# Will this change to a Trainium2 kernel pass its check?

The kernel runs 3 model parts in a row (wan, longf, mobilellm) on the 8 cores of one Trainium2 chip. It is written with Tile and Bass and kept as a source tree under src/, which a build step joins into one file. The check builds it, runs it in the instruction-level simulator with the race detector on, and compares the outputs with a reference. The source before the change passes.

## The change

~~~diff
--- a/src/common/order.py
+++ b/src/common/order.py
@@ -5,10 +5,12 @@
 def chain(*stages):
     for s in stages:
         yield from s
-def first(n, stage):
-    for _ in range(n):
-        next(stage, None)
-        yield
+def play(*steps):
+    for stage, n in steps:
+        if n is None:
+            drain(stage)
+        for _ in range(n or 0):
+            next(stage, None)
 def along(main, *lanes):
     owed = [0.0] * len(lanes)
     for step, _ in enumerate(main):
--- a/src/common/residual.py
+++ b/src/common/residual.py
@@ -1,20 +1,22 @@
 LAG = 3
 def share_and_add(ctx, name, part_buf, recv_buf, chunks, product, finish, ahead, add):
-    net, lines, sent = ctx.net, ctx.net.pair_lines(chunks), []
+    net, lines, sent, late = ctx.net, ctx.net.pair_lines(chunks), [], None
+    def send(c, ps):
+        part, recv = ctx.arena.next(part_buf), ctx.arena.next(recv_buf)
+        finish(c, part, ps)
+        sent.append((recv, net.swap(f"{name}.{c}", recv, part, lines[c])))
+        ahead(c, part)
     def join(c):
         recv, t = sent[c]
         net.land(t, ctx.nc.vector)
         add(c, recv)
         net.retire(f"{name}.{c}", ctx.nc.vector)
-    for c in range(chunks):
-        part, recv = ctx.arena.next(part_buf), ctx.arena.next(recv_buf)
-        finish(c, part, product(c))
-        sent.append((recv, net.swap(f"{name}.{c}", recv, part, lines[c])))
-        ahead(c, part)
-        if c >= LAG:
-            join(c - LAG)
-        yield
-    for c in range(max(0, chunks - LAG), chunks):
-        join(c)
+    for c in range(chunks + 1 + LAG):
+        ps = product(c) if c < chunks else None
+        if late is not None:
+            send(c - 1, late)
+        late = ps
+        if c > LAG:
+            join(c - LAG - 1)
         yield
 
--- a/src/wan/attention.py
+++ b/src/wan/attention.py
@@ -4,7 +4,7 @@
 from src.common.types import F32
 from src.common.vectors import wide
 from src.wan.config import HEADS, T
-S, TR, AV = (4, 6), (3,), (2,)
+S, TR, AV = (4, 6), (3,), (1, 2)
 def attend(ctx, keys, values, mix):
     nc, a, vec = ctx.nc, ctx.arena, ctx.vecs["wan"]
     q, rq, ps, p, pT, st, out = a["qT"], a["rq"], {}, {}, {}, {}, {}
@@ -27,7 +27,10 @@
         if j == 0:
             out[g] = ctx.banks.take(AV, (128, 4, 128), F32)
         accumulate(nc, out[g][:, j, :], [(v[:, 128 * i:128 * i + 128], pT[u][:, b, :]) for b, v in enumerate(values)])
+    def keep(u):
+        t, i = divmod(u, HEADS)
         if i in (3, 5):
-            nc.vector.tensor_add(mix[t][:, 4 * g:4 * g + j + 1, :], out[g][:, 0:j + 1, :], wide(vec.col("b_v", 4 * g, j + 1), 128))
-    yield from pipeline(2 * HEADS, (0, scores), (1, weights), (2, turn), (3, sums))
+            g, n = i // 4, i % 4 + 1
+            nc.vector.tensor_add(mix[t][:, 4 * g:4 * g + n, :], out[g][:, 0:n, :], wide(vec.col("b_v", 4 * g, n), 128))
+    yield from pipeline(2 * HEADS, (0, scores), (1, weights), (2, turn), (3, sums), (4, keep))
 
--- a/src/wan/cross.py
+++ b/src/wan/cross.py
@@ -4,26 +4,35 @@
 from src.common.tables import LN_EXP
 from src.common.types import ACT, ALU, AXIS, F32
 from src.common.vectors import wide
-from src.wan.config import KT
-from src.wan.proj import query_scale, row_sums
+from src.wan.config import HEADS, KT
+from src.wan.proj import query_scale
 S, TR, AV, ACC = (4, 5, 6, 7), (3,), (2,), (0, 1)
 def queries(ctx, t, xb, cq, stat, stat_in):
     nc, a, vec = ctx.nc, ctx.arena, ctx.vecs["wan"]
-    sq = a.next("csq")
-    for g, n in ((0, 4), (1, 2)):
-        ps = ctx.banks.take(ACC, (128, n, 128), F32)
+    sq, ps = a.next("csq"), {}
+    def products(g, n):
+        ps[g] = ctx.banks.take(ACC, (128, n, 128), F32)
         for j in range(n):
             i = 4 * g + j
             w = ctx.stream.get(f"w_cq.{i // 3}", shape=(12, 384))
             at = 128 * (i % 3)
-            accumulate(nc, ps[:, j, :], [(w[:, k, at:at + 128], xb[:, k, :]) for k in range(KT)])
-            if j == 1 and g == 0:
-                yield
+            accumulate(nc, ps[g][:, j, :], [(w[:, k, at:at + 128], xb[:, k, :]) for k in range(KT)])
+    def keep(g, n):
         rows = slice(4 * g, 4 * g + n)
-        nc.vector.tensor_add(cq[:, rows, :], ps[:], wide(vec.col("b_cq", 4 * g, n), 128))
+        nc.vector.tensor_add(cq[:, rows, :], ps[g][:], wide(vec.col("b_cq", 4 * g, n), 128))
         nc.scalar.activation(sq[:, rows, :], cq[:, rows, :], ACT.Square)
-        yield
-    ctx.sums[t] = row_sums(ctx, ACC, f"cq{t}", sq, stat, stat_in, [slice(0, 128)])
+    products(0, 4)
+    yield
+    products(1, 2)
+    keep(0, 4)
+    yield
+    keep(1, 2)
+    yield
+    ps = ctx.banks.take(ACC, (128, 1), F32)
+    accumulate(nc, ps[:], [(sq[:, i, :], ctx.consts.ones[:, 0:1]) for i in range(HEADS)])
+    yield
+    nc.vector.tensor_copy(stat[:], ps[:])
+    ctx.sums[t] = ctx.net.swap(f"cq{t}", stat_in, stat)
     yield
 def attend(ctx, t, cq, stat, stat_in, rc, mix):
     nc, a, vec = ctx.nc, ctx.arena, ctx.vecs["wan"]
@@ -32,9 +41,12 @@
         ps[u], st[u] = ctx.banks.take(S, (128, 2, 256), F32), a.next("st")
         for j in range(2):
             nc.tensor.matmul(ps[u][:, j, :], cq[:, 2 * u + j, :], ck[:, 2 * u + j, :], start=True, stop=True)
+    yield
+    for u in range(3):
         nc.vector.tensor_reduce(st[u][:, 0:2], ps[u][:], axis=AXIS.X, op=ALU.max, negate=True)
     yield
     query_scale(ctx, f"cq{t}", ctx.sums[t], stat, stat_in, rc)
+    yield
     def weights(u):
         p[u] = a.next("p")
         nc.vector.tensor_scalar(st[u][:, 2:4], st[u][:, 0:2], rc[:], None, op0=ALU.mult)
@@ -55,8 +67,9 @@
         for j in range(2):
             i = 2 * u + j
             accumulate(nc, out[g][:, i - 4 * g, :], [(cv[:, b, 128 * i:128 * i + 128], pT[u][:, 2 * j + b, :]) for b in range(2)])
+    def keep(u):
         if u:
-            n = 4 if u == 1 else 2
+            g, n = u // 2, 4 if u == 1 else 2
             nc.vector.tensor_add(mix[:, 4 * g:4 * g + n, :], out[g][:, 0:n, :], wide(vec.col("b_cv", 4 * g, n), 128))
-    yield from pipeline(3, (0, weights), (1, turn), (2, sums))
+    yield from pipeline(3, (0, weights), (1, turn), (2, sums), (2, keep))
 
--- a/src/wan/ffn.py
+++ b/src/wan/ffn.py
@@ -13,8 +13,8 @@
     h = a["h2T"]
     ps = ctx.banks.take((3,), (128, 128), F32)
     column_sums(ctx, ps[:], [xb[:, k, :] for k in range(KT)])
+    yield
     nc.scalar.mul(mean[:], ps[:], 1.0 / D)
-    yield
     for c in range(3):
         rows = slice(4 * c, 4 * c + 4)
         nc.vector.tensor_sub(cen[:, rows, :], res[:, rows, :], mean[:].unsqueeze(1).broadcast_to([128, 4, 128]))
@@ -22,6 +22,7 @@
     yield
     ps = ctx.banks.take((3,), (128, 128), F32)
     column_sums(ctx, ps[:], [sq[:, k, :] for k in range(KT)])
+    yield
     rsqrt(ctx, rstd[:], ps[:], D, EPS)
     yield
     for c in range(3):
@@ -29,7 +30,7 @@
         nc.vector.tensor_mul(cen[:, rows, :], cen[:, rows, :], rstd[:].unsqueeze(1).broadcast_to([128, 4, 128]))
         for k in range(4 * c, 4 * c + 4):
             nc.vector.tensor_scalar(h[:, t, k, :], cen[:, k, :], a["mod_plus"][:, 1, k:k + 1], mod(ctx, 3, k), op0=ALU.mult, op1=ALU.add)
-    yield
+        yield
 def up(ctx, tiles, t=None):
     nc, vec, hid, h = ctx.nc, ctx.vecs["wan"], ctx.arena["hid"], ctx.arena["h2T"]
     for m in tiles:
--- a/src/wan/layer.py
+++ b/src/wan/layer.py
@@ -1,4 +1,4 @@
-from src.common.order import along, chain, drain
+from src.common.order import drain, play
 from src.wan import attention, cross, ffn, ln1, mod, proj, reduce, source, start
 from src.wan.config import HEADS, T
 from src.wan.proj import TURN
@@ -8,8 +8,9 @@
     ctx.stream.ahead(3)
     start.source_vectors(ctx)
     start.vectors(ctx)
+    ctx.stream.ahead(4)
     start.memory_rows(ctx)
-    ctx.stream.ahead(6)
+    ctx.stream.ahead(3)
     start.more_vectors(ctx)
     fetch_more()
     ctx.consts.cast()
@@ -27,8 +28,6 @@
     sent = mod.post(ctx)
     start.products(ctx)
     start.source_products(ctx)
-    drain(start.memory(ctx), source.project(ctx))
-    ctx.source_sent = source.send(ctx)
     start.rotary(ctx)
     ln1.residual(ctx, 1, res[1])
     mod.land(ctx, sent)
@@ -67,6 +66,10 @@
     ctx.q_sums = proj.row_sums(ctx, TURN, "q", sq, a["qstat"], a["qstat_in"], [slice(0, 128), slice(128, 256)])
     ctx.arrivals = [*ctx.net.forward(ctx.k_sent), *ctx.net.forward(ctx.v_sent)]
     yield
+def source_positions(ctx):
+    yield from start.memory(ctx)
+    yield from source.project(ctx)
+    ctx.source_sent = source.send(ctx)
 def before_attention(ctx, res):
     proj.query_scale(ctx, "q", ctx.q_sums, ctx.arena["qstat"], ctx.arena["qstat_in"], ctx.arena["rq"])
     ctx.vecs["wan"].turn(TURN)
@@ -80,30 +83,32 @@
     a, net, nc = ctx.arena, ctx.net, ctx.nc
     ctx.k_in, ctx.v_in, ctx.sums = [a.next("k_in") for _ in range(3)], [a.next("v_in") for _ in range(3)], {}
     res = begin(ctx, fetch_more)
-    k = keys(ctx)
-    for _ in range(HEADS + 2):
-        next(k)
-    drain(along(values(ctx), (k, 0, 1)), queries(ctx))
-    drain(before_attention(ctx, res), prepare)
-    ctx.stream.hold(net, ctx.arrivals[-1])
+    k, v, pieces = keys(ctx), values(ctx), before_attention(ctx, res)
+    play((k, HEADS + 2), (v, 2), (k, None), (v, None), (queries(ctx), None), (source_positions(ctx), None), (pieces, None), (prepare, None))
     for t in ctx.arrivals:
         net.land(t, nc.tensor)
     k_tiles = [a["k_own"], *ctx.k_in]
     v_rows = [v[:, t, :] for v in (a["v_own"], *ctx.v_in) for t in range(2)]
     mix, xb, cq, stat, stat_in, rc = ([a.next(n) for _ in range(2)] for n in ("mixT", "xb", "cqT", "cstat", "cstat_in", "rc"))
+    look = attention.attend(ctx, k_tiles, v_rows, mix)
     out = [reduce.attention_out(ctx, t, "w_o", mix[t], res[t], xb[t], 2, "in_o") for t in range(2)]
     query = [cross.queries(ctx, t, xb[t], cq[t], stat[t], stat_in[t]) for t in range(2)]
-    drain(along(attention.attend(ctx, k_tiles, v_rows, mix), (out[0], 9, 1)))
+    play((look, 10), (out[0], 1), (look, 1), (out[0], 1), (look, 1), (out[0], 1), (look, 1), (out[0], 1), (look, 1),
+         (out[0], 1), (look, 1), (out[0], 1), (look, None), (out[0], 1), (query[0], 1))
     for name in ("k_near", "k_far", "k_hop", "v_near", "v_far", "v_hop"):
         net.retire(name, nc.tensor)
     mix2, xb2 = [a.next("mixT") for _ in range(2)], [a.next("xb") for _ in range(2)]
     seek = [cross.attend(ctx, t, cq[t], stat[t], stat_in[t], rc[t], mix2[t]) for t in range(2)]
     out2 = [reduce.attention_out(ctx, t, "w_co", mix2[t], res[t], xb2[t], None, "in_co") for t in range(2)]
-    drain(query[0], along(seek[0], (chain(reduce.add_bias(ctx, res[0], 2), out[1]), 0, 1)))
-    drain(along(out2[0], (chain(query[1], reduce.add_bias(ctx, res[1], 2)), 2, 1)))
-    drain(along(seek[1], (ffn.norm(ctx, 0, res[0], xb2[0]), 0, 1)))
-    drain(along(out2[1], (ffn.up(ctx, range(0, 9), 0), 2, 1.5)))
-    drain(along(ffn.norm(ctx, 1, res[1], xb2[1]), (reduce.add_bias(ctx, res[0], 1), 0, 1)), ffn.up(ctx, range(0, 9), 1),
-          reduce.add_bias(ctx, res[1], 1), ffn.up(ctx, range(9, 18)))
+    norm = [ffn.norm(ctx, t, res[t], xb2[t]) for t in range(2)]
+    play((query[0], 1), (out[1], 1), (query[0], 2), (out[1], 1), (query[0], 1), (out[1], 1), (seek[0], 1), (out[1], 1), (seek[0], 3),
+         (out[1], 1), (seek[0], 1), (out[1], 1), (seek[0], 1), (out[1], 1), (query[1], 1), (seek[0], 1), (query[1], 2), (seek[0], 1),
+         (reduce.add_bias(ctx, res[0], 2), None), (out2[0], 1), (query[1], 1), (out2[0], 1), (query[1], 1), (out2[0], 1), (seek[1], 1), (out2[0], 1),
+         (seek[1], 3), (out2[0], 1), (seek[1], 1), (out2[0], 1), (seek[1], 1), (out2[0], 1), (norm[0], 1), (seek[1], 1), (norm[0], 1),
+         (seek[1], 1), (reduce.add_bias(ctx, res[1], 2), None), (out2[1], 1), (norm[0], 2), (out2[1], 1), (norm[0], 1), (out2[1], 1), (norm[0], 1), (out2[1], 1),
+         (norm[0], 1))
+    up = [ffn.up(ctx, range(18), t) for t in range(2)]
+    play((up[0], 3), (out2[1], 1), (up[0], 1), (out2[1], 1), (up[0], 1), (out2[1], 1), (norm[1], 1), (up[0], 1), (norm[1], 1),
+         (reduce.add_bias(ctx, res[0], 1), None), (up[0], 1), (norm[1], 1), (up[0], 1), (norm[1], None), (up[0], None), (reduce.add_bias(ctx, res[1], 1), None), (up[1], None))
     drain(ffn.down(ctx, res, half_done))
 
--- a/src/wan/plan.py
+++ b/src/wan/plan.py
@@ -10,23 +10,23 @@
         Buf("b_vrows", (16, 128), BF16, s, s), Buf("b_vcols", (128, 16), F32, s, s),
         Buf("e_vrows", (24, 128), BF16, s, "w_mod"), Buf("e_vcols", (128, 24), F32, s, "w_q"),
         Buf("w_vrows", (96, 128), BF16, s, "w_mem"), Buf("w_vcols", (128, 96), F32, s, "w_down"),
-        Buf("s_vrows", (8, 128), BF16, s, "w_mod"), Buf("s_vcols", (128, 8), F32, s, "w_mod"),
-        Buf("bg", (128, 12), F32, s, "w_q"), Buf("gg", (128, 2), F32, s, "w_mod"), Buf("bg_source", (128, 2), F32, s, "w_mod"),
+        Buf("s_vrows", (8, 128), BF16, s, "w_mod"), Buf("s_vcols", (128, 8), F32, s, "w_mem"),
+        Buf("bg", (128, 12), F32, s, "w_q"), Buf("gg", (128, 2), F32, s, "w_mem"), Buf("bg_source", (128, 2), F32, s, "w_mem"),
         Buf("mod_own", (128, 9), F32, s, "w_mod"), Buf("mod_rows", (9, 128), F32, s, "w_mod"),
         Buf("mods_rows", (72, 128), F32, s, "w_mod"), Buf("mods", (128, 72), F32, s, "w_down"),
         Buf("mod_plus", (128, 2, KT), F32, s, "w_up"), Buf("mod_bias", (128, 3, KT), F32, s, "w_down"),
         Buf("x_rows", (128, 2, 1536), BF16, s, "w_mod"), Buf("n_rows", (128, 2, 1536), BF16, s, "w_mod"),
         Buf("bn", (128, 2, 3, 6), F32, s, s), Buf("mv", (128, 2, 2), F32, s, s),
         Buf("nT", (128, 2, KT, 128), BF16, s, "w_mod"),
-        Buf("mem_rows", (128, 2, 1536), BF16, s, "w_mod"), Buf("memT", (128, KT, MEM), BF16, s, "w_mod"),
-        Buf("ck_part", (128, 2, MEM), BF16, s, "w_q"), Buf("cv_part", (128, 2, 192), BF16, s, "w_q"),
-        Buf("ck_sq", (128, 2, MEM), BF16, s, "w_mod"), Buf("ck_sum", (1, MEM), F32, s, "w_q"), Buf("ck_sums", (8, MEM), F32, s, "w_mem"),
+        Buf("mem_rows", (128, 2, 1536), BF16, s, "w_mem"), Buf("memT", (128, KT, MEM), BF16, "w_q", "w_mem"),
+        Buf("ck_part", (128, 2, MEM), BF16, "w_mem", "w_mem"), Buf("cv_part", (128, 2, 192), BF16, "w_mem", "w_mem"),
+        Buf("ck_sq", (128, 2, MEM), BF16, "w_mem", "w_mem"), Buf("ck_sum", (1, MEM), F32, "w_mem", "w_mem"), Buf("ck_sums", (8, MEM), F32, s, "w_mem"),
         Buf("xres", (128, KT, 128), F32, s, "w_down", copies=2),
         Buf("hT", (128, 2, KT, 128), BF16, "w_mod", "w_q"),
         Buf("cs_rows", (128, 2, 2, 64), BF16, s, "w_mod"), Buf("cs_twice", (128, 2, 2, 128), BF16, s, "w_mod"),
         Buf("cosT", (128, T), F32, s, "w_q"), Buf("sinT", (128, T), F32, s, "w_q"),
-        Buf("xg", (128, 2, T), BF16, "w_kv", "w_mem", copies=3), Buf("sq", (128, 6, T), BF16, "w_kv", "w_mem", copies=2),
-        Buf("t1", (128, 2, T), F32, "w_kv", "w_mem", copies=2), Buf("t3", (128, 2, T), F32, "w_kv", "w_mem", copies=3),
+        Buf("xg", (128, 2, T), BF16, "w_kv", "w_q", copies=2), Buf("sq", (128, 6, T), BF16, "w_kv", "w_q"),
+        Buf("t1", (128, 2, T), F32, "w_kv", "w_q", copies=2), Buf("t3", (128, 2, T), F32, "w_kv", "w_kv", copies=3),
         Buf("kstat", (128, T), F32, "w_kv", "w_q"), Buf("kstat_in", (128, T), F32, s, "w_kv"),
         Buf("rk", (128, T), F32, "w_kv", "w_mem", copies=2),
         Buf("qstat", (128, 2), F32, s, "w_down"), Buf("qstat_in", (128, 2), F32, s, "w_down"), Buf("rq", (128, 2), F32, s, "w_down"),
@@ -60,11 +60,11 @@
         out.append(Load(f"{w}.{c}", ((0, 128, (12, n)), None, tall(ins["wan_" + w], slice(384 * c, 384 * c + n)))))
     for c in range(3):
         tall12("w_mod", c)
-    out.append(Load("w_ckv", ((0, 128, (12, 192)), None, tall(ins["wan_w_ck"], slice(0, 192))),
-                    ((12 * 192, 128, (12, 192)), None, tall(ins["wan_w_cv"], slice(0, 192)))))
     for w in ("w_k", "w_v", "w_q"):
         for c in range(2):
             tall12(w, c)
+    out.append(Load("w_ckv", ((0, 128, (12, 192)), None, tall(ins["wan_w_ck"], slice(0, 192))),
+                    ((12 * 192, 128, (12, 192)), None, tall(ins["wan_w_cv"], slice(0, 192)))))
     for w in ("w_o", "w_cq", "w_co"):
         for c in range(2):
             if w == "w_cq":
~~~

## Review

The diff rewrites share_and_add in src/common/residual.py so that each chunk's product is issued just before the previous chunk is finished and sent, in the same step. Which callers hand in product, finish, ahead and add, and where are the order helpers along, chain, drain, first and pipeline used?

~~~text
$ grep -rnE 'share_and_add|import .*(along|chain|drain|first|pipeline|play)|first\(|attention_out|def (pipeline|along|drain)|add_bias|row_sums|source_sent|hold\(' src
src/wan/proj.py:46:def row_sums(ctx, ring, name, sq, stat, stat_in, tokens):
src/wan/reduce.py:2:from src.common.residual import share_and_add
src/wan/reduce.py:7:def attention_out(ctx, t, weight, mix, res, xb, scale, recv):
src/wan/reduce.py:27:    yield from share_and_add(ctx, f"{weight}{t}", "part", recv, 3, product, finish, ahead, add)
src/wan/reduce.py:28:def add_bias(ctx, res, row):
src/wan/cross.py:2:from src.common.order import pipeline
src/wan/cross.py:8:from src.wan.proj import query_scale, row_sums
src/wan/cross.py:26:    ctx.sums[t] = row_sums(ctx, ACC, f"cq{t}", sq, stat, stat_in, [slice(0, 128)])
src/wan/layer.py:1:from src.common.order import along, chain, drain
src/wan/layer.py:31:    ctx.source_sent = source.send(ctx)
src/wan/layer.py:67:    ctx.q_sums = proj.row_sums(ctx, TURN, "q", sq, a["qstat"], a["qstat_in"], [slice(0, 128), slice(128, 256)])
src/wan/layer.py:74:    yield from source.finish(ctx, ctx.source_sent)
src/wan/layer.py:78:        yield from reduce.add_bias(ctx, r, 0)
src/wan/layer.py:88:    ctx.stream.hold(net, ctx.arrivals[-1])
src/wan/layer.py:94:    out = [reduce.attention_out(ctx, t, "w_o", mix[t], res[t], xb[t], 2, "in_o") for t in range(2)]
src/wan/layer.py:101:    out2 = [reduce.attention_out(ctx, t, "w_co", mix2[t], res[t], xb2[t], None, "in_co") for t in range(2)]
src/wan/layer.py:102:    drain(query[0], along(seek[0], (chain(reduce.add_bias(ctx, res[0], 2), out[1]), 0, 1)))
src/wan/layer.py:103:    drain(along(out2[0], (chain(query[1], reduce.add_bias(ctx, res[1], 2)), 2, 1)))
src/wan/layer.py:106:    drain(along(ffn.norm(ctx, 1, res[1], xb2[1]), (reduce.add_bias(ctx, res[0], 1), 0, 1)), ffn.up(ctx, range(0, 9), 1),
src/wan/layer.py:107:          reduce.add_bias(ctx, res[1], 1), ffn.up(ctx, range(9, 18)))
src/wan/attention.py:2:from src.common.order import pipeline
src/wan/ffn.py:3:from src.common.residual import share_and_add
src/wan/ffn.py:76:    yield from share_and_add(ctx, "w_down", "part", "in_down", 6, product, finish, ahead, add)
src/mobilellm/layer.py:2:from src.common.order import drain
src/mobilellm/layer.py:34:    x1 = sublayer.attention_out(ctx, mix)
src/mobilellm/sublayer.py:3:from src.common.order import drain
src/mobilellm/sublayer.py:4:from src.common.residual import share_and_add
src/mobilellm/sublayer.py:11:def attention_out(ctx, mix):
src/mobilellm/sublayer.py:26:    drain(share_and_add(ctx, "m_o", "m_part", "m_in_o", 3, product, _finish(ctx), ahead, add))
src/mobilellm/sublayer.py:69:    drain(share_and_add(ctx, "m_down", "m_part", "m_in_d", 3, product, _finish(ctx), ahead, add))
src/mobilellm/attention.py:2:from src.common.order import pipeline
src/schedule.py:5:from src.common.order import chain, drain
src/common/stream.py:26:    def hold(self, net, t):
src/common/order.py:1:def drain(*stages):
src/common/order.py:8:def first(n, stage):
src/common/order.py:12:def along(main, *lanes):
src/common/order.py:24:def pipeline(n, *steps):
src/common/residual.py:2:def share_and_add(ctx, name, part_buf, recv_buf, chunks, product, finish, ahead, add):
src/longf/layer.py:1:from src.common.order import drain
src/longf/layer.py:18:    x1 = sublayer.attention_out(ctx, ctx.arena["l_mix"])
(45 lines in all)
~~~

The printed lines of the result name four callers: src/wan/reduce.py line 27 with 3 chunks, src/wan/ffn.py line 76 with 6, and src/mobilellm/sublayer.py lines 26 and 69; they also show hold at src/common/stream.py line 26. In src/wan/reduce.py, which PSUM ring does product take, and what do finish, ahead and add read and write?

~~~text
$ cat -n src/wan/reduce.py | sed -n '1,40p'
1	from src.common.matmul import accumulate
2	from src.common.residual import share_and_add
3	from src.common.types import F32
4	from src.common.vectors import wide
5	from src.wan.mod import mod
6	ACC = (0, 1)
7	def attention_out(ctx, t, weight, mix, res, xb, scale, recv):
8	    nc, xa = ctx.nc, {}
9	    def product(c):
10	        ps = ctx.banks.take(ACC, (128, 4, 128), F32)
11	        for j in range(4):
12	            m = 4 * c + j
13	            w, at = ctx.stream.get(f"{weight}.{m // 6}", shape=(6, 768)), 128 * (m % 6)
14	            accumulate(nc, ps[:, j, :], [(w[:, i, at:at + 128], mix[:, i, :]) for i in range(6)])
15	        return ps
16	    def finish(c, part, ps):
17	        if scale is None:
18	            nc.scalar.copy(part[:], ps[:])
19	        else:
20	            nc.vector.tensor_mul(part[:], ps[:], wide(mod(ctx, scale, 4 * c, 4), 128))
21	    def ahead(c, part):
22	        xa[c] = ctx.arena.next("xa")
23	        nc.gpsimd.tensor_add(xa[c][:], res[:, 4 * c:4 * c + 4, :], part[:])
24	    def add(c, got):
25	        nc.vector.tensor_add(xb[:, 4 * c:4 * c + 4, :], xa[c][:], got[:])
26	        nc.gpsimd.tensor_add(res[:, 4 * c:4 * c + 4, :], xa[c][:], got[:])
27	    yield from share_and_add(ctx, f"{weight}{t}", "part", recv, 3, product, finish, ahead, add)
28	def add_bias(ctx, res, row):
29	    nc, bias = ctx.nc, ctx.arena["mod_bias"]
30	    for c in range(3):
31	        rows = res[:, 4 * c:4 * c + 4, :]
32	        nc.gpsimd.tensor_add(rows, rows, wide(bias[:, row, 4 * c:4 * c + 4], 128))
33	    yield
~~~

In src/wan/reduce.py lines 6 to 15 product takes banks (0, 1) and reads weight with stream.get, lines 17 to 20 read the bank later, and xa and part come from ctx.arena. The diff lets src/wan/attention.py take (1, 2). How do banks.take and arena.next in src/common/arena.py choose a slot and order its reuse?

~~~text
$ cat -n src/common/arena.py | sed -n '1,80p'
1	from dataclasses import dataclass
2	from concourse import bass, mybir
3	BANK = 2048
4	LIMIT = 212_800
5	@dataclass(frozen=True)
6	class Buf:
7	    name: str
8	    shape: tuple
9	    dtype: object
10	    first: str
11	    last: str
12	    copies: int = 1
13	    @property
14	    def slot_bytes(self):
15	        n = 1
16	        for d in self.shape[1:]:
17	            n *= d
18	        return -(-n * mybir.dt.size(self.dtype) // 32) * 32
19	    @property
20	    def bytes(self):
21	        return self.slot_bytes * self.copies
22	def place(bufs, stages):
23	    at = {s: i for i, s in enumerate(stages)}
24	    span = {b.name: (at[b.first], at[b.last]) for b in bufs}
25	    placed = {}
26	    for b in sorted(bufs, key=lambda b: -b.bytes * (1 + span[b.name][1] - span[b.name][0])):
27	        lo, hi = span[b.name]
28	        assert lo <= hi, b.name
29	        taken = sorted((placed[o.name], placed[o.name] + o.bytes) for o in bufs
30	                       if o.name in placed and span[o.name][0] <= hi and lo <= span[o.name][1])
31	        off = 0
32	        for a, z in taken:
33	            if off + b.bytes <= a:
34	                break
35	            off = max(off, z)
36	        assert off + b.bytes <= LIMIT, f"SBUF plan: no room for {b.name}"
37	        placed[b.name] = off
38	    return placed
39	class Arena:
40	    def __init__(self, pool, bufs, stages):
41	        self.pool, self.bufs = pool, {b.name: b for b in bufs}
42	        assert len(self.bufs) == len(bufs), "two buffers of one name"
43	        self.offsets, self.made, self.turn = place(bufs, stages), {}, {}
44	    def __getitem__(self, name):
45	        if name not in self.made:
46	            self.made[name] = self.next(name)
47	        return self.made[name]
48	    def next(self, name):
49	        b = self.bufs[name]
50	        turn = self.turn[name] = self.turn.get(name, -1) + 1
51	        off = self.offsets[name] + b.slot_bytes * (turn % b.copies)
52	        return self.pool.tile(list(b.shape), b.dtype, name=f"{name}_{turn}", offset=off)
53	class Banks:
54	    def __init__(self, pool):
55	        self.pool, self.turn, self.count = pool, {}, 0
56	    def take(self, ring, shape, dtype):
57	        turn = self.turn[ring] = self.turn.get(ring, -1) + 1
58	        self.count += 1
59	        bank = ring[turn % len(ring)]
60	        return self.pool.tile(list(shape), dtype, name=f"ps{self.count}", offset=bank * BANK)
~~~

In src/common/arena.py lines 22 to 38 buffers may share bytes when their stage spans are disjoint, and lines 48 to 60 allocate a pool tile at a fixed offset, so emission order decides. Hazards: a bank or slot retaken before its last reader is emitted, and spans shortened too far. In which order does src/wan/layer.py emit memory, source, keys, values and queries?

~~~text
$ cat -n src/wan/layer.py | sed -n '5,84p'
5	def begin(ctx, fetch_more):
6	    a = ctx.arena
7	    start.inputs(ctx)
8	    ctx.stream.ahead(3)
9	    start.source_vectors(ctx)
10	    start.vectors(ctx)
11	    start.memory_rows(ctx)
12	    ctx.stream.ahead(6)
13	    start.more_vectors(ctx)
14	    fetch_more()
15	    ctx.consts.cast()
16	    mod.activate(ctx)
17	    for t in range(2):
18	        ln1.stats(ctx, t)
19	    mod.condition(ctx)
20	    part = mod.own_part(ctx)
21	    for t in range(2):
22	        ln1.normalize(ctx, t)
23	        next(part)
24	    res = [a.next("xres") for _ in range(2)]
25	    ln1.residual(ctx, 0, res[0])
26	    drain(part)
27	    sent = mod.post(ctx)
28	    start.products(ctx)
29	    start.source_products(ctx)
30	    drain(start.memory(ctx), source.project(ctx))
31	    ctx.source_sent = source.send(ctx)
32	    start.rotary(ctx)
33	    ln1.residual(ctx, 1, res[1])
34	    mod.land(ctx, sent)
35	    ln1.modulate(ctx)
36	    return res
37	def keys(ctx):
38	    a, nc, vec = ctx.arena, ctx.nc, ctx.vecs["early"]
39	    sq, sums = a.next("sq"), []
40	    def done(j, xg):
41	        t3 = a.next("t3")
42	        proj.rope(ctx, xg, lambda t1, t2: nc.vector.tensor_add(t3[:], t1[:], t2[:]))
43	        sums.append(t3)
44	    yield from proj.heads(ctx, "w_k", lambda k: a["hT"][:, :, k, :], lambda i: vec.col("g_kn", i), lambda i: a["bg"][:, 6 + i:7 + i],
45	                          lambda i: vec.col("b_k", i), sq, done)
46	    t = proj.post_key_sums(ctx, "kstat", sq, "kstat", "kstat_in")
47	    yield
48	    rk = a.next("rk")
49	    proj.key_scale(ctx, "kstat", t, "kstat", "kstat_in", rk)
50	    wide = rk[:].unsqueeze(1).broadcast_to([128, 2, T])
51	    for j in range(3):
52	        nc.vector.tensor_mul(a["k_own"][:, 2 * j:2 * j + 2, :], sums[j][:], wide)
53	    ctx.k_sent = ctx.net.gather("k", *ctx.k_in, a["k_own"])
54	    yield
55	def values(ctx):
56	    a = ctx.arena
57	    yield from proj.values(ctx, "w_v", lambda t, k: a["hT"][:, t, k, :], a["v_own"])
58	    ctx.v_sent = ctx.net.gather("v", *ctx.v_in, a["v_own"])
59	    yield
60	def queries(ctx):
61	    a, nc, vec = ctx.arena, ctx.nc, ctx.vecs["early"]
62	    sq = a.next("sq")
63	    def done(j, xg):
64	        proj.rope(ctx, xg, lambda t1, t2: nc.vector.tensor_add(a["qT"][:, 2 * j:2 * j + 2, :], t1[:], t2[:]))
65	    yield from proj.heads(ctx, "w_q", lambda k: a["hT"][:, :, k, :], lambda i: vec.col("g_qn", i), lambda i: a["bg"][:, i:i + 1],
66	                          lambda i: vec.col("b_q", i), sq, done)
67	    ctx.q_sums = proj.row_sums(ctx, TURN, "q", sq, a["qstat"], a["qstat_in"], [slice(0, 128), slice(128, 256)])
68	    ctx.arrivals = [*ctx.net.forward(ctx.k_sent), *ctx.net.forward(ctx.v_sent)]
69	    yield
70	def before_attention(ctx, res):
71	    proj.query_scale(ctx, "q", ctx.q_sums, ctx.arena["qstat"], ctx.arena["qstat_in"], ctx.arena["rq"])
72	    ctx.vecs["wan"].turn(TURN)
73	    yield
74	    yield from source.finish(ctx, ctx.source_sent)
75	    ctx.net.retire("source", ctx.nc.vector)
76	    mod.biases(ctx)
77	    for r in res:
78	        yield from reduce.add_bias(ctx, r, 0)
79	def run(ctx, fetch_more, prepare, half_done):
80	    a, net, nc = ctx.arena, ctx.net, ctx.nc
81	    ctx.k_in, ctx.v_in, ctx.sums = [a.next("k_in") for _ in range(3)], [a.next("v_in") for _ in range(3)], {}
82	    res = begin(ctx, fetch_more)
83	    k = keys(ctx)
84	    for _ in range(HEADS + 2):
~~~

src/wan/layer.py lines 27 to 35 emit memory and source before keys, and the diff moves source_positions behind queries, next to shortened spans in src/wan/plan.py. Bank hazard: attention sums on (1, 2) beside products on (0, 1) interleaved by play. How does src/common/order.py's pipeline order its steps and count its yields, so that the play counts can be worked through?

~~~text
$ cat -n src/common/order.py | sed -n '1,32p'
1	def drain(*stages):
2	    for s in stages:
3	        for _ in s:
4	            pass
5	def chain(*stages):
6	    for s in stages:
7	        yield from s
8	def first(n, stage):
9	    for _ in range(n):
10	        next(stage, None)
11	        yield
12	def along(main, *lanes):
13	    owed = [0.0] * len(lanes)
14	    for step, _ in enumerate(main):
15	        for n, (stage, first, rate) in enumerate(lanes):
16	            if step >= first:
17	                owed[n] += rate
18	            while owed[n] >= 1.0:
19	                owed[n] -= 1.0
20	                next(stage, None)
21	        yield
22	    for stage, _, _ in lanes:
23	        yield from stage
24	def pipeline(n, *steps):
25	    for i in range(n + max(skew for skew, _ in steps)):
26	        for skew, work in steps:
27	            if 0 <= i - skew < n:
28	                work(i - skew)
29	        yield
~~~

The order of pipeline's steps comes from src/common/order.py; the counts in play decide which attention sums precede which product. In src/wan/attention.py, which heads does each step u stand for, when does sums take a bank of AV, and where were the old reads of that bank?

~~~text
$ cat -n src/wan/attention.py | sed -n '1,36p'
1	from src.common.matmul import accumulate
2	from src.common.order import pipeline
3	from src.common.softmax import divide, exponents, flip
4	from src.common.types import F32
5	from src.common.vectors import wide
6	from src.wan.config import HEADS, T
7	S, TR, AV = (4, 6), (3,), (2,)
8	def attend(ctx, keys, values, mix):
9	    nc, a, vec = ctx.nc, ctx.arena, ctx.vecs["wan"]
10	    q, rq, ps, p, pT, st, out = a["qT"], a["rq"], {}, {}, {}, {}, {}
11	    def scores(u):
12	        t, i = divmod(u, HEADS)
13	        ps[u] = ctx.banks.take(S, (128, 1024), F32)
14	        for b, k in enumerate(keys):
15	            nc.tensor.matmul(ps[u][:, T * b:T * b + T], q[:, i, 128 * t:128 * t + 128], k[:, i, :], start=True, stop=True)
16	    def weights(u):
17	        t = u // HEADS
18	        p[u], st[u] = a.next("p"), a.next("st")
19	        exponents(ctx, ps[u][:], p[u][:], st[u], rq[:, t:t + 1])
20	    def turn(u):
21	        divide(ctx, p[u][:], st[u])
22	        pT[u] = a.next("pT")
23	        flip(ctx, TR, p[u][:], [(128 * b, 128) for b in range(8)], pT[u][:], nc.vector.tensor_copy if u % 3 == 2 else nc.scalar.copy)
24	    def sums(u):
25	        t, i = divmod(u, HEADS)
26	        g, j = divmod(i, 4)
27	        if j == 0:
28	            out[g] = ctx.banks.take(AV, (128, 4, 128), F32)
29	        accumulate(nc, out[g][:, j, :], [(v[:, 128 * i:128 * i + 128], pT[u][:, b, :]) for b, v in enumerate(values)])
30	        if i in (3, 5):
31	            nc.vector.tensor_add(mix[t][:, 4 * g:4 * g + j + 1, :], out[g][:, 0:j + 1, :], wide(vec.col("b_v", 4 * g, j + 1), 128))
32	    yield from pipeline(2 * HEADS, (0, scores), (1, weights), (2, turn), (3, sums))
~~~

pipeline runs steps in listed order, one yield per index, so look step i emits sums(i-3), then keep(i-4). Bank 1 of AV is retaken at i=9 for u=6 and read by keep(9) at i=13, while products 0 and 1, after i=9 and i=10, take both banks of ACC. How does src set up the pools that decide such an overlap?

~~~text
$ grep -rnE 'tile_pool|TilePool|TileContext|Banks\(|Arena\(|Stream\(|STAGES|stages|ACC = |ACC, |\(0, 1\), \(|HEADS =|HEADS,.*=|banks\.take' src
src/main.py:9:def tile_stack_wan_longf_mobilellm_kernel(tc: tile.TileContext, ins: dict, outs: list) -> None:
src/main.py:10:    with tc.tile_pool(name="arena", bufs=1) as sbuf, tc.tile_pool(name="banks", bufs=1, space=bass.MemoryType.PSUM) as psum:
src/wan/proj.py:5:ACC, TURN = (0, 1, 2, 3), (4, 5, 6, 7)
src/wan/proj.py:11:        ps = ctx.banks.take(ACC, (128, T), F32)
src/wan/proj.py:29:    ps = ctx.banks.take(TURN, (128, 2, T), F32)
src/wan/proj.py:36:    ps = ctx.banks.take(ACC, (128, T), F32)
src/wan/proj.py:48:    ps = ctx.banks.take(ring, (128, len(tokens)), F32)
src/wan/proj.py:64:            ps = ctx.banks.take(ACC, (128, 384), F32)
src/wan/reduce.py:6:ACC = (0, 1)
src/wan/reduce.py:10:        ps = ctx.banks.take(ACC, (128, 4, 128), F32)
src/wan/cross.py:9:S, TR, AV, ACC = (4, 5, 6, 7), (3,), (2,), (0, 1)
src/wan/cross.py:14:        ps = ctx.banks.take(ACC, (128, n, 128), F32)
src/wan/cross.py:26:    ctx.sums[t] = row_sums(ctx, ACC, f"cq{t}", sq, stat, stat_in, [slice(0, 128)])
src/wan/cross.py:32:        ps[u], st[u] = ctx.banks.take(S, (128, 2, 256), F32), a.next("st")
src/wan/cross.py:54:            out[g] = ctx.banks.take(AV, (128, 4, 128), F32)
src/wan/config.py:4:HEADS, HD = 6, 128
src/wan/output.py:8:            ps = ctx.banks.take((4, 5, 6, 7), (128, 6, 128), BF16)
src/wan/source.py:6:ACC = (0, 1, 2, 3)
src/wan/source.py:13:        ps = ctx.banks.take(ACC, (128, MEM), F32)
src/wan/source.py:18:    ps = ctx.banks.take(ACC, (1, MEM), F32)
src/wan/source.py:22:        ps = ctx.banks.take(ACC, (128, COLS), F32)
src/wan/source.py:44:    ps = ctx.banks.take((3,), (128, MEM), F32)
src/wan/plan.py:5:STAGES = ["w_start", "w_mod", "w_kv", "w_q", "w_mem", "w_att", "w_cross", "w_ln2", "w_up", "w_down", "w_out"]
src/wan/mod.py:9:    ps = ctx.banks.take(RING, (128, 12), BF16)
src/wan/mod.py:19:    cond, ps = a["condT"], ctx.banks.take((0,), (128, 9), F32)
src/wan/mod.py:27:    ps = ctx.banks.take((1,), (9, 128), F32)
src/wan/mod.py:37:    ps = ctx.banks.take((1,), (128, 72), F32)
src/wan/attention.py:13:        ps[u] = ctx.banks.take(S, (128, 1024), F32)
src/wan/attention.py:28:            out[g] = ctx.banks.take(AV, (128, 4, 128), F32)
src/wan/ffn.py:9:ACC = (0, 1, 2, 3, 4, 5, 6, 7)
src/wan/ffn.py:14:    ps = ctx.banks.take((3,), (128, 128), F32)
src/wan/ffn.py:23:    ps = ctx.banks.take((3,), (128, 128), F32)
src/wan/ffn.py:40:            ps = ctx.banks.take(ACC, (128, T), F32)
src/wan/ffn.py:44:            ps = ctx.banks.take(ACC, (128, 128), F32)
src/wan/ffn.py:55:        ps = ctx.banks.take(ACC, (128, 2, T), F32)
src/mobilellm/handover.py:15:    ps = ctx.banks.take((0, 1), (128, T), F32)
src/mobilellm/config.py:4:HEADS, KV, HD, RATIO = 9, 3, 64, 3
src/mobilellm/plan.py:5:STAGES = ["m_in", "m_qkv", "m_att", "m_o", "m_norm", "m_ff", "m_down", "m_out"]
src/mobilellm/sublayer.py:17:        ps = ctx.banks.take(RING, (T, 384), F32)
src/mobilellm/sublayer.py:35:        ps = ctx.banks.take((4, 5), (128, m, T), BF16)
(83 lines in all)
~~~

src/main.py line 10 builds both pools with bufs=1, and reduce.py's (0, 1) meets attention's new (1, 2) in bank 1. The diff's ffn.norm also yields after its sums in bank 3, which cross.py's TR shares. Where does the library decide the release of a tile whose offset a later tile takes while the older is still used?

~~~text
$ grep -rnE 'overlap|[Dd]eadlock|def (tile|release|_release|alloc)\b|released|program order|reorder|in-order|in order' lib/concourse/tile.py
(library or docs, not printed)
~~~

The grep pointed in lib/concourse/tile.py to line 93, on a slot state whose scheduling would deadlock, line 596, a flag for overlaps, and line 1581, where tile is defined. From the grep's line 1581, what does tile do with an offset argument when an older tile holds the same bytes: wait, release, or refuse?

~~~text
$ cat -n lib/concourse/tile.py | sed -n '1581,1660p'
(library or docs, not printed)
~~~

Lines 1581 to 1660 of lib/concourse/tile.py did not show it: this tile has no offset argument and only wraps a one-slot pool. src/common/arena.py lines 52 and 60 pass offset to a pool's tile. Which pages of docs state how tiles at one pool offset are ordered, and when the older tile counts as free?

~~~text
$ grep -rnE 'offset=|same offset|overlapping tile|last use|earlier tile|older tile|slot.*(free|release|wait)|release.*(slot|tile)|program order.*(engine|queue)|reorder' docs
(library or docs, not printed)
~~~

The grep pointed to docs/trainium-docs/programming-models/02-tile.md: line 48 says that overlapping offset tiles wait by writing order, line 206 that the compile ends in a deadlock where the slot an instruction waits for is given back by nothing but a later instruction of its own engine, line 224 that a heap orders by priority. Does src select the written order or priorities, and where does cross.py flip through bank 3?

~~~text
$ grep -rnE 'manual_schedule|priority|schedul|in_order|def flip|flip\(|banks\.take\(ring|TileContext|TR = |column_sums\(' src
src/main.py:3:from src import schedule
src/main.py:9:def tile_stack_wan_longf_mobilellm_kernel(tc: tile.TileContext, ins: dict, outs: list) -> None:
src/main.py:11:        schedule.run(tc, ins, outs, sbuf, psum)
src/wan/proj.py:37:    column_sums(ctx, ps[:], [sq[:, i, :] for i in range(HEADS)])
src/wan/proj.py:48:    ps = ctx.banks.take(ring, (128, len(tokens)), F32)
src/wan/cross.py:50:        flip(ctx, TR, p[u][:, 0:512], [(128 * b, 128) for b in range(4)], pT[u][:, 0:4, :], nc.vector.tensor_copy)
src/wan/attention.py:23:        flip(ctx, TR, p[u][:], [(128 * b, 128) for b in range(8)], pT[u][:], nc.vector.tensor_copy if u % 3 == 2 else nc.scalar.copy)
src/wan/ffn.py:15:    column_sums(ctx, ps[:], [xb[:, k, :] for k in range(KT)])
src/wan/ffn.py:24:    column_sums(ctx, ps[:], [sq[:, k, :] for k in range(KT)])
src/mobilellm/handover.py:17:    column_sums(ctx, out, [sq[:, :, k % 6, :] for k in range(KT)])
src/mobilellm/attention.py:24:        flip(ctx, TR, p[h][:], [(T * b, T) for b in range(4)], pT[i][:, :, j, :], nc.vector.tensor_copy if h % 2 else nc.scalar.copy)
src/mobilellm/qkv.py:19:    ps_b, ps_a = ctx.banks.take(ring, (T, 448), F32), ctx.banks.take(ring, (T, 512), F32)
src/mobilellm/qkv.py:27:    ps = ctx.banks.take(ring, (128, 6, T), BF16)
src/schedule.py:30:    with tc.manual_schedule():
src/common/transpose.py:6:        ps = ctx.banks.take(ring, (128, n, p), BF16)
src/common/vectors.py:21:        ps = self.ctx.banks.take(ring, (128, 128), BF16)
src/common/layernorm.py:5:    ps = ctx.banks.take(ring, (128, t), F32)
src/common/layernorm.py:6:    column_sums(ctx, ps[:], [xb[:, i, :] for i in range(k)])
src/common/layernorm.py:12:    ps = ctx.banks.take(ring, (128, t), F32)
src/common/layernorm.py:13:    column_sums(ctx, ps[:], [sq[:, i, :] for i in range(k)])
src/common/softmax.py:17:def flip(ctx, ring, p, blocks, out, copy):
src/common/softmax.py:19:    ps = ctx.banks.take(ring, (128, len(blocks), m), BF16)
src/common/norms.py:9:def column_sums(ctx, out, tiles):
src/longf/attention.py:25:        flip(ctx, TR, p[u][:], [(TILE * j, TILE) for j in range(5)], pT[u][:], nc.vector.tensor_copy if u % 2 else nc.scalar.copy)
src/longf/qkv.py:11:        ps = ctx.banks.take(ring, (128, T), F32)
src/longf/qkv.py:15:        ps = ctx.banks.take(ring, (TILE, OWN), F32)
src/longf/qkv.py:19:        ps = ctx.banks.take(ring, (128, T), F32)
~~~

src/schedule.py line 30 opens manual_schedule without engines=, so each engine keeps the written order; cross.py line 50 flips through bank 3 with tensor_copy on nc.vector. Docs page 02-tile.md, line 48, from the earlier grep, was cut off: does a new tile's first write there wait for each use of the older overlapping tile, also for uses emitted later?

~~~text
$ cat -n docs/trainium-docs/programming-models/02-tile.md | sed -n '46,66p'
(library or docs, not printed)
~~~

The docs page answers yes: a first write waits for the last use of tiles written earlier on those bytes. In bank 1 the earlier tile is the group of u=6; its last use, keep(9), comes at i=13, after products 0 and 1 at i=9 and i=10. Not opened: src/common/stream.py, start.py and the bank-3 releases in full. Does the check stop on this cycle?

## Verdict

1. The change moves attention's AV ring from (2,) to (1, 2), delays its mix write to keep at skew 4, and interleaves out[0] by play. Before, sums used bank 2, apart from reduce.py's ACC banks (0, 1).
2. HEADS is 6. By order.py lines 25 to 29, step i runs sums(i-3), then keep(i-4). AV is taken at u=0, 4, 6, 10, so u=6 takes bank 1 at i=9. sums(7) to sums(9) write it at i=10 to 12; keep(9) reads it at i=13.
3. play runs (look, 10), i=0 to 9, then one out[0] step, then look i=10, then out[0]. With the new share_and_add those steps call product(0) and product(1). Two successive ACC takes alternate banks 0 and 1, so one lands in bank 1 whatever the turn.
4. schedule.py line 30 opens manual_schedule, so each engine keeps the written order. The docs make a first write wait for the last use of tiles written earlier on its bytes. That product's matmul waits for keep(9), which needs sums(8) and sums(9), later matmuls likely on the same engine queue: a cycle, while line 206 of 02-tile.md asks for a written order that can run.
5. Bank 3: norm[0]'s sums are read after seek[1]'s turn(2), but cross.py line 50 copies on nc.vector and the read is nc.scalar.mul, so likely no cycle.
6. Open: w_ckv's stream order, dropped hold, shortened spans in plan.py. Step 4 weighs most and fires: deadlock.

Forecast: deadlock.

## The check

~~~text
tile_stack_wan_longf_mobilellm.py: 52 modules, 1804 lines
E   concourse.bass_interp.DeadlockException: Deadlock detected!
E   Tile ps81_8434 (needed by I-8435, InstMatmult from src/common/matmul.py:4) is waiting for a slot of tag 'offset=2048 bytes=2048 bufs=1 align_bytes=32' of pool 'banks' (bufs=1); all of that tag's slots are held by ps77_8363.
E   If the tiles on a line above must be live at the same time, raise bufs= for their tag or give some of them another tag.
E   If tiles on the same bytes must be live at the same time, give one of them other bytes, for example with offset= or a larger ring window.
Core 0 deadlocked waiting for tile slot ps81_8434 (space=PSUM, bytes=262144, tag=Some("offset=2048 bytes=2048 bufs=1 align_bytes=32_banks_98")) in I-8435
(cores stuck: [0]; every core's waits and its program are in check.log)
1 failed
~~~

## Finding the cause

The message answers yes: ps81 at offset 2048, which is bank 1, waits for ps77, and the build stopped in I-8435. Which uses of ps77_8363 still stand ahead of its release in check.log, and what is queued behind I-8435?

~~~text
$ grep -rnE 'ps77_8363|ps81_8434|I-8435\b' check.log
2:Core 0, ins I-8436, InstMatmult from src/common/matmul.py:4 deadlocked waiting for instruction I-8435, InstMatmult from src/common/matmul.py:4 to start in instruction I-8436
522:Core 0, ins I-9428, InstMatmult from src/common/matmul.py:4 deadlocked waiting for instruction I-8435, InstMatmult from src/common/matmul.py:4 to start in instruction I-9428
526:Core 0, ins I-9429, InstMatmult from src/common/matmul.py:4 deadlocked waiting for instruction I-8435, InstMatmult from src/common/matmul.py:4 to start in instruction I-9429
530:Core 0, ins I-9430, InstMatmult from src/common/matmul.py:4 deadlocked waiting for instruction I-8435, InstMatmult from src/common/matmul.py:4 to start in instruction I-9430
534:Core 0, ins I-9431, InstMatmult from src/common/matmul.py:4 deadlocked waiting for instruction I-8435, InstMatmult from src/common/matmul.py:4 to start in instruction I-9431
538:Core 0, ins I-9432, InstMatmult from src/common/matmul.py:4 deadlocked waiting for instruction I-8435, InstMatmult from src/common/matmul.py:4 to start in instruction I-9432
542:Core 0, ins I-9433, InstMatmult from src/common/matmul.py:4 deadlocked waiting for instruction I-8435, InstMatmult from src/common/matmul.py:4 to start in instruction I-9433
545:Core 0, ins I-9434, InstMatmult from src/common/matmul.py:4 deadlocked waiting for instruction I-8435, InstMatmult from src/common/matmul.py:4 to start in instruction I-9434
549:Core 0, ins I-9435, InstMatmult from src/common/matmul.py:4 deadlocked waiting for instruction I-8435, InstMatmult from src/common/matmul.py:4 to start in instruction I-9435
553:Core 0, ins I-9436, InstMatmult from src/common/matmul.py:4 deadlocked waiting for instruction I-8435, InstMatmult from src/common/matmul.py:4 to start in instruction I-9436
558:Core 0, ins I-9437, InstMatmult from src/common/matmul.py:4 deadlocked waiting for instruction I-8435, InstMatmult from src/common/matmul.py:4 to start in instruction I-9437
562:Core 0, ins I-9438, InstMatmult from src/common/matmul.py:4 deadlocked waiting for instruction I-8435, InstMatmult from src/common/matmul.py:4 to start in instruction I-9438
566:Core 0, ins I-9439, InstMatmult from src/common/matmul.py:4 deadlocked waiting for instruction I-8435, InstMatmult from src/common/matmul.py:4 to start in instruction I-9439
570:Core 0, ins I-9440, InstMatmult from src/common/matmul.py:4 deadlocked waiting for instruction I-8435, InstMatmult from src/common/matmul.py:4 to start in instruction I-9440
575:Core 0, ins I-9441, InstMatmult from src/common/matmul.py:4 deadlocked waiting for instruction I-8435, InstMatmult from src/common/matmul.py:4 to start in instruction I-9441
580:Core 0, ins I-9442, InstMatmult from src/common/matmul.py:4 deadlocked waiting for instruction I-8435, InstMatmult from src/common/matmul.py:4 to start in instruction I-9442
[cut]
~~~

The first 40 of 59 lines did not list the uses of ps77, but show matmul after matmul, from I-8436 on, waiting for I-8435 to start. Which vector additions from src/wan/attention.py does check.log hold as stuck, and what do they wait for?

~~~text
$ grep -rnE 'src/wan/attention.py|ps77|BassTileRelease|TensorTensor.*waiting.*(release|start)' check.log
58:Core 0, ins I-8732, InstMatmult from src/wan/attention.py:15 deadlocked waiting for instruction I-8463, InstMatmult from src/common/matmul.py:4 to start in instruction I-8732
59:Core 0, ins I-8733, InstMatmult from src/wan/attention.py:15 deadlocked waiting for instruction I-8732, InstMatmult from src/wan/attention.py:15 to start in instruction I-8733
60:Core 0, ins I-8734, InstMatmult from src/wan/attention.py:15 deadlocked waiting for instruction I-8733, InstMatmult from src/wan/attention.py:15 to start in instruction I-8734
61:Core 0, ins I-8734, InstMatmult from src/wan/attention.py:15 deadlocked waiting for instruction I-8732, InstMatmult from src/wan/attention.py:15 to start in instruction I-8734
62:Core 0, ins I-8735, InstMatmult from src/wan/attention.py:15 deadlocked waiting for instruction I-8733, InstMatmult from src/wan/attention.py:15 to start in instruction I-8735
63:Core 0, ins I-8735, InstMatmult from src/wan/attention.py:15 deadlocked waiting for instruction I-8732, InstMatmult from src/wan/attention.py:15 to start in instruction I-8735
64:Core 0, ins I-8735, InstMatmult from src/wan/attention.py:15 deadlocked waiting for instruction I-8734, InstMatmult from src/wan/attention.py:15 to start in instruction I-8735
65:Core 0, ins I-8745, InstMatmult from src/common/softmax.py:21 deadlocked waiting for instruction I-8735, InstMatmult from src/wan/attention.py:15 to start in instruction I-8745
186:Core 0, ins I-9053, InstTensorTensor from src/wan/reduce.py:23 deadlocked waiting for instruction I-24854, InstRemoteWaitInc from src/common/exchange.py:54 to start in instruction I-9053
187:Core 0, ins I-9056, InstTensorReduce from src/common/softmax.py:6 deadlocked waiting for instruction I-8733, InstMatmult from src/wan/attention.py:15 to complete in instruction I-9056
188:Core 0, ins I-9056, InstTensorReduce from src/common/softmax.py:6 deadlocked waiting for instruction I-8735, InstMatmult from src/wan/attention.py:15 to complete in instruction I-9056
189:Core 0, ins I-9056, InstTensorReduce from src/common/softmax.py:6 deadlocked waiting for instruction I-8732, InstMatmult from src/wan/attention.py:15 to complete in instruction I-9056
190:Core 0, ins I-9056, InstTensorReduce from src/common/softmax.py:6 deadlocked waiting for instruction I-8734, InstMatmult from src/wan/attention.py:15 to complete in instruction I-9056
193:Core 0, ins I-9058, InstActivation from src/common/softmax.py:12 deadlocked waiting for instruction I-8733, InstMatmult from src/wan/attention.py:15 to complete in instruction I-9058
194:Core 0, ins I-9058, InstActivation from src/common/softmax.py:12 deadlocked waiting for instruction I-8734, InstMatmult from src/wan/attention.py:15 to complete in instruction I-9058
195:Core 0, ins I-9058, InstActivation from src/common/softmax.py:12 deadlocked waiting for instruction I-8735, InstMatmult from src/wan/attention.py:15 to complete in instruction I-9058
[cut]
~~~

check.log answers: the addition I-9369 at src/wan/attention.py line 34 waits for matmuls I-8761 and I-9079 to complete and for copy I-9359 to start; no line names ps77's uses. By the take order, ps77 is likely the group of u=6. With the sums back in bank 2 and keep listed ahead of turn and sums, does the build get past I-8435?

The message names ps81 at offset 2048, which is bank 1, needed by matmul I-8435, while ps77 holds the slot. The change set it off in src/wan/attention.py line 7: AV became (1, 2), while reduce.py line 6 keeps ACC = (0, 1). The group of u=6 takes bank 1 at look step i=9. play then emits product(0), look step i=10 and product(1). Takes from i=9 on give ps77 to sums(6), ps78 to product(0), ps79 to scores(10), ps80 to the flip and ps81 to product(1), likely the order met. ps77 is last read by keep(9) at i=13, which needs sums(8) and sums(9). Their matmuls stand behind product(1) under manual_schedule, so I-8435 waits for matmuls behind itself.

~~~diff
--- a/src/wan/attention.py
+++ b/src/wan/attention.py
@@ -4,7 +4,7 @@
 from src.common.types import F32
 from src.common.vectors import wide
 from src.wan.config import HEADS, T
-S, TR, AV = (4, 6), (3,), (1, 2)
+S, TR, AV = (4, 6), (3,), (2,)
 def attend(ctx, keys, values, mix):
     nc, a, vec = ctx.nc, ctx.arena, ctx.vecs["wan"]
     q, rq, ps, p, pT, st, out = a["qT"], a["rq"], {}, {}, {}, {}, {}
@@ -32,5 +32,5 @@
         if i in (3, 5):
             g, n = i // 4, i % 4 + 1
             nc.vector.tensor_add(mix[t][:, 4 * g:4 * g + n, :], out[g][:, 0:n, :], wide(vec.col("b_v", 4 * g, n), 128))
-    yield from pipeline(2 * HEADS, (0, scores), (1, weights), (2, turn), (3, sums), (4, keep))
+    yield from pipeline(2 * HEADS, (0, scores), (1, weights), (4, keep), (2, turn), (3, sums))
 
~~~

The build should get past I-8435, because attention's sums hold bank 2 alone and keep of one group is emitted before sums of the next takes that bank. The late read and the interleaving stay. The check likely passes; the unread parts, stream order and the feed-forward's bank 3, are the remaining risk.

~~~text
tile_stack_wan_longf_mobilellm.py: 52 modules, 1804 lines
Relative error of output 0 in the simulator: 2.441e-03
Relative error of output 1 in the simulator: 4.992e-03
Relative error of output 2 in the simulator: 5.871e-03
1 passed
~~~

The fix was run again with one part left out at a time (lines of the changed kernel):
- src/wan/attention.py:7: needed; without it: E   concourse.bass_interp.DeadlockException: Deadlock detected!
- src/wan/attention.py:35: not needed, the check passes without it.

What is left of the fix, which passes:

~~~diff
--- a/src/wan/attention.py
+++ b/src/wan/attention.py
@@ -4,7 +4,7 @@
 from src.common.types import F32
 from src.common.vectors import wide
 from src.wan.config import HEADS, T
-S, TR, AV = (4, 6), (3,), (1, 2)
+S, TR, AV = (4, 6), (3,), (2,)
 def attend(ctx, keys, values, mix):
     nc, a, vec = ctx.nc, ctx.arena, ctx.vecs["wan"]
     q, rq, ps, p, pT, st, out = a["qT"], a["rq"], {}, {}, {}, {}, {}
~~~

## Why

The change set AV in src/wan/attention.py to (1, 2) while ACC in src/wan/reduce.py stays (0, 1), so both rings hold bank 1. The build stopped at matmul I-8435: ps81, at offset 2048, waited for ps77. Counted from the code, not printed, ps77 is the group of u=6 and ps81 is product(1). play emits product(1) before sums(8) and sums(9), which still write that group, and before keep(9) reads it; under manual_schedule the matmuls of these sums stand behind I-8435, a cycle. With AV alone put back to (2,) the check passed; with keep alone moved a deadlock came again. In these runs the build stopped when a product took the bank of a head group still awaiting sums, and passed when group and products, though interleaved, had separate banks.

Read before the verdict: src/wan/reduce.py:1-40, src/common/arena.py:1-80, src/wan/layer.py:5-84, src/common/order.py:1-32, src/wan/attention.py:1-36, lib/concourse/tile.py:1581-1660, docs/trainium-docs/programming-models/02-tile.md:46-66.
